# Will this change to a Trainium2 kernel pass its check?

The kernel runs 3 model parts in a row (starcoder3, gmlpb, pe) on the 8 cores of one Trainium2 chip. It is written with Tile and Bass and kept as a source tree under src/, which a build step joins into one file. The check builds it, runs it in the instruction-level simulator with the race detector on, and compares the outputs with a reference. The source before the change passes.

## The change

~~~diff
--- a/src/pe/attend.py
+++ b/src/pe/attend.py
@@ -17,7 +17,7 @@
         bank=bank,
         last=head == HEADS - 1,
     )
-def run(k):
+def run(k, extra):
     m = k.mem
     weights, turned = Ring([f"pe_p{i}" for i in range(3)]), Ring([f"pe_pT{i}" for i in range(3)])
     att, banks = Attention(k, Ring([0, 1]), weights, turned, Ring([2, 3]), m["small"]), Ring([6, 7])
@@ -28,7 +28,8 @@
         parts.group(f"pe_part{t}", m[f"pe_part{t}"][:, cols], pairs, mixed[t])
     def pieces(i):
         t, one = divmod(i - HEADS - 1, HEADS)
-        return [lambda mixed: project(t, one, mixed)] if 0 <= t < TILES else []
+        others = [lambda mixed, work=extra.pop(0): work(banks)] if extra else []
+        return others + ([lambda mixed: project(t, one, mixed)] if 0 <= t < TILES else [])
     def mixed_out(t):
         return m["pe_mix"][:, P * t : P * t + P], k.bank(OUT[t % 2])[:, 0:P]
     def everything():
--- a/src/pe/layer.py
+++ b/src/pe/layer.py
@@ -17,28 +17,27 @@
     y1 = Output(k, "y1", lambda t: m["gm_y"][16 * t : 16 * t + 16, :], 512, k.outs[1][:, :], range(4))
     halves = [m[f"pe_out{j}"] for j in range(COLS)]
     y2 = LastOutput(k, halves, lambda t, cols: m[f"pe_y{cols.start // 512}"][16 * t : 16 * t + 16, :], k.outs[2], range(TILES))
-    with meeting(k, [m["pe_h"][:], *k.rest.buffers(range(3, 5)), y1.all[:]]) as meet:
+    with meeting(k, [m["pe_h"][:], y1.all[:]]) as meet:
         rows.collect(k, 1, lambda: m["gm_x"][:], "gm_y")
         enter.stats(k)
         enter.norm(k)
         meet.gather_turned(m["pe_h"][:], m["pe_h_own"])
-        k.rest.send(meet, range(3, 5))
         y1.send(meet)
-    k.stream.hold(["pe_h"])
-    late_loads(k)
     enter.tables(k)
     for one in (*before, y1):
         one.write()
     k.rest.fill("pe_h")
     qkv.run(k)
     k.rest.fill("pe_qkv")
+    late_loads(k)
     recv = [m[f"pe_recv{t}"][:] for t in range(TILES)]
     high = [k.rest.output(range(2)), k.rest.output(range(2, 5))]
-    with meeting(k, recv + [m["pe_h2"][:], high[0].all[:]]) as meet:
-        high[0].send(meet)
-        attend.run(k)
+    with meeting(k, recv + [m["pe_h2"][:], high[0].all[:], *k.rest.buffers(range(3, 5))]) as meet:
+        k.rest.send(meet, range(3, 5))
+        attend.run(k, k.rest.pieces(2))
         send_parts(k, meet)
         k.rest.fill("pe_parts")
+        high[0].send(meet)
         with section(k, "pe_mid"):
             sums, turns = Ring([0, 1]), Ring([2, 3])
             ready = owned.collect_attention(k, sums)
--- a/src/schedule.py
+++ b/src/schedule.py
@@ -15,8 +15,8 @@
     k.stream, k.side_stream = Stream(k, "sp", k.sp, 12), Stream(k, "act", k.act, 5)
     with k.tc.manual_schedule():
         program(k)
-GAPS = {"upA": 2, "low": 3, "gm_norm": 1, "gm_h": 3, "gm_stats": 3, "gm_parts": 3}
-GAPS |= {"pe_h": 3, "pe_qkv": 2, "pe_parts": 1, "pe_h2": 4}
+GAPS = {"upA": 2, "low": 3, "gm_norm": 1, "gm_h": 2, "gm_stats": 2, "gm_parts": 2}
+GAPS |= {"pe_h": 4, "pe_qkv": 2, "pe_parts": 3, "pe_h2": 5}
 def program(k):
     k.rest = Rest(k, GAPS)
     setup.matrices(k)
--- a/src/starcoder3/layer.py
+++ b/src/starcoder3/layer.py
@@ -36,7 +36,6 @@
     for c in (A, B):
         residual.add_bias(k, c, "b_o")
     q.run(k)
-    k.stream.send([loads.w_down(k, b) for b in range(3)])
 def attention(k):
     m, woven = k.mem, attend.Woven(k)
     outs = [m[f"sc_recv{t}"][:] for t in range(TILES)] + [m[f"sc_h2{c.name}{half}"][:] for c in (A, B) for half in range(2)]
@@ -49,6 +48,8 @@
         woven.extra = [lambda mixed, j=j: sum_piece(mixed, j) for j in range(COLS)]
         woven.run("sc_att2", 1)
         attend.send(k, meet, [2])
+        k.stream.hold(["sc_recv2"])
+        k.stream.send([loads.w_down(k, b) for b in range(3)])
         woven.run("sc_att3", 2)
         residual.norm(k, A)
         woven.run("sc_att4", 1)
--- a/src/starcoder3/rest.py
+++ b/src/starcoder3/rest.py
@@ -38,6 +38,10 @@
                 down.high_rows(k, (A, B)[i // PIECES], 1 + i % PIECES, banks, i % 2)
             banks.over(k)
         self.summed = steps.stop
+    def pieces(self, n):
+        steps = range(self.summed, self.summed + n)
+        self.summed = steps.stop
+        return [lambda banks, i=i: down.high_rows(self.k, (A, B)[i // PIECES], 1 + i % PIECES, banks, True) for i in steps]
     def output(self, tiles):
         k = self.k
         chunk = A if tiles.start < B.first else B
~~~

## Review

The change moves the k.rest.send of range(3, 5), late_loads, high[0].send and the w_down loads, and runs rest pieces inside pe/attend.py. How does src/starcoder3/rest.py count the steps that fill, send and output rely on?

~~~text
$ cat -n src/starcoder3/rest.py | sed -n '1,48p'
1	from src.common.order import Ring, section
2	from src.common.parts import Parts
3	from src.common.root import Output
4	from src.starcoder3 import down
5	from src.starcoder3.config import A, B, COLS, TILES
6	PIECES = COLS - 1
7	class Rest:
8	    def __init__(self, k, gaps):
9	        self.k, self.gaps, self.made, self.sent, self.summed, self.turn = k, gaps, 0, 0, 0, 0
10	    def fill(self, gap):
11	        n = self.gaps[gap]
12	        if not n:
13	            return
14	        k, groups = self.k, range(self.made, min(self.made + n, PIECES * TILES))
15	        if not groups:
16	            return self.sums(n)
17	        self.turn += 1
18	        with section(k, f"sc_rest{self.turn}"):
19	            parts = Parts(k, Ring([6, 7]), ("act",))
20	            for g in groups:
21	                down.group(k, parts, g // PIECES, 1 + g % PIECES)
22	            parts.banks.over(k)
23	        self.made = groups.stop
24	    def buffers(self, tiles):
25	        return [self.k.mem[f"sc_high_recv{t}"][:] for t in tiles]
26	    def send(self, meet, tiles):
27	        assert tiles.stop * PIECES <= self.made
28	        down.send(self.k, meet, "high", tiles)
29	        self.sent = tiles.stop
30	    def sums(self, n):
31	        k, last = self.k, PIECES if self.sent < TILES else 2 * PIECES
32	        steps = range(self.summed, min(self.summed + n, last))
33	        if not steps or self.sent < A.n:
34	            return
35	        with section(k, f"sc_sums{self.summed}"):
36	            banks = Ring([6, 7])
37	            for i in steps:
38	                down.high_rows(k, (A, B)[i // PIECES], 1 + i % PIECES, banks, i % 2)
39	            banks.over(k)
40	        self.summed = steps.stop
41	    def output(self, tiles):
42	        k = self.k
43	        chunk = A if tiles.start < B.first else B
44	        def rows(t):
45	            first = 16 * (t - chunk.first)
46	            return k.mem[f"sc_x1{chunk.name}"][first : first + 16, :]
47	        out = k.outs[0][128 * tiles.start : 128 * tiles.stop, 512:]
48	        return Output(k, f"y0_high{tiles.start}", rows, 512 * COLS, out, tiles, 512)
~~~

In rest.py line 27 the send asserts tiles.stop * PIECES <= made, and lines 31 to 34 bound the sums. Which banks and which tiles does high_rows in src/starcoder3/down.py use?

~~~text
$ cat -n src/starcoder3/down.py | sed -n '1,33p'
1	from src.common.collect import add_parts, shifted
2	from src.starcoder3.config import A, B, CHUNKS, COLS, P, ROWS, UP_BLOCKS
3	def group(k, parts, t, j, ready=None):
4	    m, chunk = k.mem, A if t < B.first else B
5	    hid, at = m[f"sc_hid{chunk.name}"], P * (t - chunk.first)
6	    pairs = [(hid[:, b, at : at + P], m[f"sc_wdown{b}"][:, 512 * j : 512 * j + 512]) for b in range(UP_BLOCKS)]
7	    if j == 0:
8	        parts.group(f"sc_low_part{t}", m[f"sc_low_part{t}"][:], pairs, ready)
9	    else:
10	        out = m[f"sc_high_part{t}"][:, 512 * (j - 1) : 512 * j]
11	        parts.group(f"sc_high_part{t}", out, pairs, ready)
12	def send(k, meet, which, tiles):
13	    for t in tiles:
14	        meet.scatter_rows(k.mem[f"sc_{which}_recv{t}"][:], k.mem[f"sc_{which}_part{t}"][:])
15	def low_rows(k, bank):
16	    m, cols = k.mem, slice(0, 512)
17	    received = [m[f"sc_low_recv{t}"][:] for t in range(5)]
18	    residual = [(shifted(k, c.rows, 16 * c.first, ROWS), m[f"sc_x1{c.name}"][:, cols]) for c in CHUNKS]
19	    psum, summed = add_parts(k, bank, received, ROWS, residual)
20	    k.DVE.wait(summed)
21	    return k.DVE.mark(k.dve.tensor_copy(m["sc_y0"][:], psum))
22	def high_rows(k, chunk, j, banks, on_act):
23	    m, rows, cols, bank = k.mem, chunk.rows, slice(512 * j, 512 * j + 512), banks.take(k.PE)
24	    x1 = m[f"sc_x1{chunk.name}"]
25	    received = [m[f"sc_high_recv{t}"][:, 512 * (j - 1) : 512 * j] for t in chunk.tiles]
26	    residual = m["ident"][0:rows, 0:rows], x1[:, cols]
27	    psum, summed = add_parts(k, bank, received, rows, [residual])
28	    line, copy = (k.ACT, k.act.copy) if on_act else (k.DVE, k.dve.tensor_copy)
29	    line.wait(summed)
30	    point = line.mark(copy(x1[:, cols], psum))
31	    banks.free(point)
32	    return point
33	assert COLS == 6
~~~

down.py lines 5 and 6 read sc_hid of the group's chunk, and each high_rows takes and frees its bank in one step. Where are fill, send, sums, buffers and output of Rest called over the whole of src/, and with which gaps?

~~~text
$ grep -rnE 'rest\.|\.fill\(|GAPS|extra|late_loads|early_loads|\.hold\(|stream\.send|side_stream' src
src/starcoder3/layer.py:14:    k.stream.send([loads.rows(k)])
src/starcoder3/layer.py:15:    k.side_stream.send([loads.affine(k), loads.vectors(k), loads.rotation(k), loads.bias_kv(k)])
src/starcoder3/layer.py:16:    k.stream.send([load for g in range(4) for load in loads.w_kv(k, g)] + [loads.w_q(k, g) for g in range(4)])
src/starcoder3/layer.py:20:    k.stream.send([(name, dmas)] + gm_loads.biases(k))
src/starcoder3/layer.py:32:    k.stream.hold(["sc_h3"])
src/starcoder3/layer.py:33:    k.stream.send(loads.residual(k))
src/starcoder3/layer.py:34:    k.stream.send([loads.w_o(k, h) for h in range(3)] + [loads.w_up(k, g) for g in range(4)])
src/starcoder3/layer.py:39:    k.stream.send([loads.w_down(k, b) for b in range(3)])
src/starcoder3/layer.py:49:        woven.extra = [lambda mixed, j=j: sum_piece(mixed, j) for j in range(COLS)]
src/starcoder3/layer.py:73:    k.stream.hold(["sc_recv4"])
src/starcoder3/layer.py:74:    k.stream.send([loads.w_down(k, b) for b in range(3, UP_BLOCKS)])
src/starcoder3/layer.py:98:        k.rest.fill("upA")
src/starcoder3/layer.py:104:        k.rest.fill("low")
src/starcoder3/attend.py:27:        self.k, self.extra = k, []
src/starcoder3/attend.py:40:        return work + [self.extra.pop(0) for _ in range(min(2, len(self.extra)))]
src/pe/layer.py:8:def early_loads(k):
src/pe/layer.py:9:    k.stream.send([loads.tables(k), loads.w_qkv(k), loads.weights(k, "o"), loads.biases(k)])
src/pe/layer.py:10:def late_loads(k):
src/pe/layer.py:11:    k.stream.send([loads.scales(k), loads.weights(k, "up"), loads.weights(k, "down")])
src/pe/layer.py:20:    with meeting(k, [m["pe_h"][:], *k.rest.buffers(range(3, 5)), y1.all[:]]) as meet:
src/pe/layer.py:25:        k.rest.send(meet, range(3, 5))
src/pe/layer.py:27:    k.stream.hold(["pe_h"])
src/pe/layer.py:28:    late_loads(k)
src/pe/layer.py:32:    k.rest.fill("pe_h")
src/pe/layer.py:34:    k.rest.fill("pe_qkv")
src/pe/layer.py:36:    high = [k.rest.output(range(2)), k.rest.output(range(2, 5))]
src/pe/layer.py:41:        k.rest.fill("pe_parts")
src/pe/layer.py:49:        k.rest.fill("pe_h2")
src/schedule.py:15:    k.stream, k.side_stream = Stream(k, "sp", k.sp, 12), Stream(k, "act", k.act, 5)
src/schedule.py:18:GAPS = {"upA": 2, "low": 3, "gm_norm": 1, "gm_h": 3, "gm_stats": 3, "gm_parts": 3}
src/schedule.py:19:GAPS |= {"pe_h": 3, "pe_qkv": 2, "pe_parts": 1, "pe_h2": 4}
src/schedule.py:21:    k.rest = Rest(k, GAPS)
src/common/collect.py:5:def add_parts(k, bank, received, rows, extra):
src/common/collect.py:7:    pairs = [(picker(k, t, rows), part) for t, part in enumerate(received)] + extra
src/gmlpb/layer.py:14:        k.stream.send(loads.w_in(k, b) + loads.w_out(k, b) + [loads.positions(k, b)])
src/gmlpb/layer.py:15:    k.stream.send(loads.late_biases(k))
src/gmlpb/layer.py:22:    k.rest.fill("gm_norm")
src/gmlpb/layer.py:25:    k.rest.fill("gm_h")
src/gmlpb/layer.py:31:    k.rest.fill("gm_stats")
src/gmlpb/layer.py:38:    k.rest.fill("gm_parts")
(43 lines in all)
~~~

The grep stopped at 40 of 43 lines. What order of layers does src/schedule.py give the program?

~~~text
$ cat -n src/schedule.py | sed -n '1,28p'
1	from src.common import setup
2	from src.common.stream import Stream
3	from src.common.vectors import Vectors
4	from src.gmlpb import layer as gm_layer
5	from src.gmlpb import plan as gm_plan
6	from src.pe import layer as pe_layer
7	from src.pe import plan as pe_plan
8	from src.starcoder3 import layer, plan
9	from src.starcoder3.rest import Rest
10	def run(k):
11	    places = plan.place(k, setup.place(k, plan.S))
12	    gm_plan.place(k, places)
13	    pe_plan.place(k, places)
14	    k.vec = Vectors(k)
15	    k.stream, k.side_stream = Stream(k, "sp", k.sp, 12), Stream(k, "act", k.act, 5)
16	    with k.tc.manual_schedule():
17	        program(k)
18	GAPS = {"upA": 2, "low": 3, "gm_norm": 1, "gm_h": 3, "gm_stats": 3, "gm_parts": 3}
19	GAPS |= {"pe_h": 3, "pe_qkv": 2, "pe_parts": 1, "pe_h2": 4}
20	def program(k):
21	    k.rest = Rest(k, GAPS)
22	    setup.matrices(k)
23	    layer.first_loads(k)
24	    layer.queries(k)
25	    layer.attention(k)
26	    layer.mlp(k)
27	    low = gm_layer.run(k)
28	    pe_layer.run(k, [low])
~~~

How does src/gmlpb/layer.py place the fills, and what else of Rest does it call?

~~~text
$ cat -n src/gmlpb/layer.py | sed -n '1,48p'
1	from src.common.exchange import meeting
2	from src.common.order import section
3	from src.common.root import Output
4	from src.common.setup import turn_vectors, warm
5	from src.gmlpb import features, loads, rows
6	from src.gmlpb.config import ROWS, TILES
7	from src.pe import layer as pe_layer
8	from src.pe.config import SCALE
9	def vectors(k):
10	    with section(k, "gm_vectors"):
11	        turn_vectors(k, 1, 5, scaled=[("pe_b_q", SCALE)])
12	def weights(k):
13	    for b in range(2):
14	        k.stream.send(loads.w_in(k, b) + loads.w_out(k, b) + [loads.positions(k, b)])
15	    k.stream.send(loads.late_biases(k))
16	def buffers(k, b):
17	    m = k.mem
18	    return [m[f"gm_h{b}"][:], m[f"gm_allstats{b}"][:]] + [m[f"gm_recv{b}{t}"][:] for t in range(TILES)]
19	def block(k, b, x, meet, late):
20	    m = k.mem
21	    rows.stats(k, b, x)
22	    k.rest.fill("gm_norm")
23	    rows.turn(k, b, x)
24	    meet.gather(m[f"gm_h{b}"][:], m["gm_h_own"][:], "R q b t -> S q b R t")
25	    k.rest.fill("gm_h")
26	    features.gates(k, b)
27	    stats, all_ = m["gm_stats"][:].rearrange("p t s -> p (t s)"), m[f"gm_allstats{b}"][:]
28	    meet.gather(all_.rearrange("p c t s -> p c (t s)"), stats, "R p f -> S p R f")
29	    late()
30	    features.values(k, b)
31	    k.rest.fill("gm_stats")
32	    warm(k, 6, f"mix{b}")
33	    features.normalize(k, b)
34	    features.mix(k, b)
35	    features.output(k, b)
36	    for t in range(TILES):
37	        meet.scatter_rows(m[f"gm_recv{b}{t}"][:], m[f"gm_part{t}"][:])
38	    k.rest.fill("gm_parts")
39	def run(k):
40	    m = k.mem
41	    low = Output(k, "y0_low", lambda t: m["sc_y0"][16 * t : 16 * t + 16, :], 512, k.outs[0][:, 0:512], range(5))
42	    outs = buffers(k, 0) + buffers(k, 1) + k.rest.buffers(range(3)) + [low.all[:]]
43	    with meeting(k, outs) as meet:
44	        block(k, 0, lambda: m["sc_y0"][0:ROWS, :], meet, lambda: low.send(meet))
45	        pe_layer.early_loads(k)
46	        rows.collect(k, 0, lambda: m["sc_y0"][0:ROWS, :], "gm_x")
47	        block(k, 1, lambda: m["gm_x"][:], meet, lambda: k.rest.send(meet, range(3)))
48	    return low
~~~

gmlpb/layer.py runs block twice. At which offsets does src/starcoder3/plan.py place sc_wdown, sc_high_recv, sc_high_part and the others, and until when?

~~~text
$ cat -n src/starcoder3/plan.py | sed -n '1,75p'
1	from src.common.kern import BF16, F32
2	from src.starcoder3.config import A, B, CHUNKS, COLS, GROUPS, HALF, HEADS, KT, ROWS, TILES, TOKENS, UP_BLOCKS, WIDTH
3	SLOT = 6144
4	RA, RB, RC, RD, RE, RF, S = 0, 31232, 61952, 92672, 129536, 147968, 166400
5	def place(k, s):
6	    at = k.mem.place
7	    weights(at)
8	    first_norm(at)
9	    for i, c in enumerate(CHUNKS):
10	        at(f"sc_x1{c.name}", [c.rows, WIDTH], BF16, s + 6144 * i, ("start", "end"))
11	    s += 12288
12	    at("sc_bias_kv", [1, 512], BF16, s, ("start", "sc_kv"))
13	    places = {"bias0": s, "att": s + 4096, "mix": s + 16640, "h2own": s + 20480, "end": s + 24320}
14	    attention(at, places)
15	    for h in range(2):
16	        at(f"sc_h2A_own{h}", [128, HALF, A.rows], BF16, places["bias0"] + 2048 + 768 * h, ("sc_collectA", "sc_upA"))
17	        own = places["end"] + 3200 if h else places["h2own"] + 2560
18	        at(f"sc_h2B_own{h}", [128, HALF, B.rows], BF16, own, ("sc_collectA", "sc_upA"))
19	        at(f"sc_h2A{h}", [128, 8, HALF, A.rows], BF16, RA + 6400 * h, ("sc_collectA", "sc_upA"))
20	        at(f"sc_h2B{h}", [128, 8, HALF, B.rows], BF16, RA + 12800 + 9216 * h, ("sc_collectA", "sc_upB"))
21	    at("sc_hidA", [128, UP_BLOCKS, 256], BF16, places["att"], ("sc_upA", "gm_1"))
22	    at("sc_hidB", [128, UP_BLOCKS, 384], BF16, places["att"] + 3072, ("sc_upA", "gm_1"))
23	    at("sc_n2A", [A.rows, WIDTH], BF16, RB, ("sc_collectA", "sc_collectA"))
24	    at("sc_n2B", [48, WIDTH], BF16, RB + SLOT, ("sc_collectA", "sc_upA"))
25	    for t in range(TILES):
26	        at(f"sc_part{t}", [128, WIDTH], BF16, RB + SLOT * t, ("sc_att", "sc_att" if t < 2 else "sc_collectA"))
27	        at(f"sc_recv{t}", [128, WIDTH], BF16, RC + SLOT * t, ("sc_att", "sc_collectA"))
28	        at(f"sc_low_part{t}", [128, 512], BF16, RB + SLOT * t, ("sc_upB", "gm_0"))
29	        at(f"sc_low_recv{t}", [128, 512], BF16, RC + SLOT * t, ("sc_upA", "gm_0"))
30	        at(f"sc_high_part{t}", [128, 512 * (COLS - 1)], BF16, RB + SLOT * t + 1024, ("gm_0", "pe_in"))
31	        at(f"sc_high_recv{t}", [128, 512 * (COLS - 1)], BF16, RD + 5120 * t, ("gm_0", "end"))
32	    at("sc_affine", [128, 4, KT], F32, places["end"] + 2560, ("start", "sc_upA"))
33	    at("vec_rows1", [128, 128], BF16, places["end"] + 2944, ("start", "sc_upA"))
34	    at("sc_affine_raw", [128, 4, KT], BF16, RC + 4 * SLOT + 1280, ("start", "sc_ln1"))
35	    at("sc_y0", [ROWS, 512], BF16, places["end"], ("gm_0", "end"))
36	    return places
37	def weights(at):
38	    for g in range(4):
39	        at(f"sc_wk{g}", [128, 6, 256], BF16, RB + SLOT * g, ("start", "sc_kv"))
40	        at(f"sc_wv{g}", [128, 6, 256], BF16, RB + SLOT * g + 3072, ("start", "sc_kv"))
41	        at(f"sc_wq{g}", [128, 6, 384], BF16, RE + 4608 * g, ("start", "sc_q"))
42	        at(f"sc_wup{g}", [128, 6, 768], BF16, RD + 9216 * g, ("start", "sc_upB"))
43	    for h in range(HEADS):
44	        at(f"sc_wo{h}", [128, WIDTH], BF16, RF + SLOT * h, ("start", "sc_collectA"))
45	    for b in range(UP_BLOCKS):
46	        base, first = (RE, "sc_att") if b < 3 else (RF, "sc_upA")
47	        at(f"sc_wdown{b}", [128, WIDTH], BF16, base + SLOT * (b % 3), (first, "gm_1"))
48	def first_norm(at):
49	    at("sc_x", [ROWS, WIDTH], BF16, RC, ("start", "sc_ln1"))
50	    at("sc_n", [ROWS, WIDTH], BF16, RC + SLOT, ("start", "sc_ln1"))
51	    own, all_ = RC + 2 * SLOT, RA
52	    for g, n in enumerate(GROUPS):
53	        at(f"sc_h_own{g}", [128, n, ROWS], BF16, own, ("start", "sc_kv"))
54	        at(f"sc_h{g}", [128, 8, n, ROWS], BF16, all_ + 256 * (g == 3), ("start", "sc_q"))
55	        own, all_ = own + 160 * n, all_ + 1280 * n
56	    at("sc_k_rows", [ROWS, 256], BF16, RC + 2 * SLOT + 3840, ("start", "sc_kv"))
57	    at("sc_k_dup", [128, 8, ROWS], BF16, RC + 2 * SLOT + 4352, ("start", "sc_kv"))
58	    at("sc_v_dup", [ROWS, 8, 128], BF16, RC + 3 * SLOT, ("start", "sc_kv"))
59	    at("sc_rot_raw", [128, 2, TILES, 64], BF16, RC + 3 * SLOT + 2048, ("start", "sc_ln1"))
60	    at("vec_rows0", [128, 128], BF16, RC + 3 * SLOT + 4608, ("start", "sc_q"))
61	    at("sc_k_raw", [128, 8, ROWS], BF16, RC + 4 * SLOT, ("start", "sc_q"))
62	def attention(at, places):
63	    s = places["att"]
64	    at("sc_q", [128, HEADS, TOKENS], BF16, s, ("sc_q", "sc_att"))
65	    at("sc_kT", [128, TOKENS], BF16, s + 3840, ("sc_q", "sc_att"))
66	    at("sc_v", [128, TILES, 128], BF16, s + 5120, ("sc_kv", "sc_att"))
67	    for i in range(3):
68	        at(f"sc_p{i}", [128, 512], BF16, s + 6400 + 1024 * i, ("sc_att", "sc_att"))
69	        at(f"sc_pT{i}", [128, 512], BF16, s + 9472 + 1024 * i, ("sc_att", "sc_att"))
70	        at(f"sc_raw{i}", [128, 384], BF16, s + 6400 + 768 * i, ("sc_q", "sc_q"))
71	    for i in range(4):
72	        at(f"sc_turn{i}", [128, 384], BF16, s + 8704 + 768 * i, ("sc_q", "sc_q"))
73	    at("sc_mix", [128, HEADS, TOKENS], BF16, places["mix"], ("sc_att", "sc_collectA"))
74	    at("sc_cos", [128, TOKENS], BF16, places["h2own"], ("start", "sc_q"))
75	    at("sc_sin", [128, TOKENS], BF16, places["h2own"] + 1280, ("start", "sc_q"))
~~~

Over which of the other tiles does src/pe/plan.py lay the pe tiles, such as the weights that late_loads fills?

~~~text
$ cat -n src/pe/plan.py | sed -n '1,41p'
1	from src.common.kern import BF16, F32
2	from src.pe.config import COLS, KT, ROWS, TILES, TOKENS, UP_BLOCKS, WIDTH
3	from src.starcoder3.plan import RA, RC, RD, RE, RF, SLOT
4	def place(k, places):
5	    at, s = k.mem.place, places["att"]
6	    at("pe_wqkv", [128, KT, 384], BF16, RC, ("gm_1", "pe_in"))
7	    at("pe_wo", [128, 1, WIDTH], BF16, RC + 2 * SLOT, ("gm_1", "pe_att"))
8	    at("pe_wup", [128, KT, 512], BF16, RE + 8192, ("pe_in", "pe_mlp"))
9	    at("pe_wdown", [128, UP_BLOCKS, WIDTH], BF16, RF, ("pe_in", "pe_mlp"))
10	    at("pe_scales", [ROWS, 2, WIDTH], BF16, RF + 8192, ("pe_in", "pe_mlp"))
11	    at("pe_bias", [33, WIDTH], BF16, RC + 2 * SLOT + 2048, ("gm_1", "pe_mlp"))
12	    at("pe_rot_raw", [128, 2, TILES, 32], BF16, RC + 2 * SLOT + 4096, ("gm_1", "pe_in"))
13	    at("pe_rot_wide", [128, 2, TILES, 128], BF16, RC + 2 * SLOT + 4480, ("gm_1", "pe_in"))
14	    at("pe_cos", [128, TOKENS], BF16, RC + 4 * SLOT, ("gm_1", "pe_in"))
15	    at("pe_sin", [128, TOKENS], BF16, RC + 4 * SLOT + 1024, ("gm_1", "pe_in"))
16	    at("pe_n", [ROWS, 512], BF16, places["h2own"], ("pe_in", "pe_in"))
17	    at("pe_h_own", [128, KT, ROWS], BF16, places["h2own"] + 1024, ("pe_in", "pe_in"))
18	    at("pe_h2_own", [128, KT, ROWS], BF16, places["h2own"] + 1792, ("pe_mid", "pe_mid"))
19	    at("pe_h", [128, 8, KT, ROWS], BF16, RA, ("pe_in", "pe_in"))
20	    at("pe_h2", [128, 8, KT, ROWS], BF16, RA + 6144, ("pe_mid", "pe_mlp"))
21	    at("pe_q", [128, TOKENS], BF16, s, ("pe_in", "pe_att"))
22	    at("pe_k", [128, TOKENS], BF16, s + 768, ("pe_in", "pe_att"))
23	    at("pe_v", [128, TILES, 128], BF16, s + 1536, ("pe_in", "pe_att"))
24	    for i in range(3):
25	        at(f"pe_raw{i}", [128, TOKENS], BF16, s + 2304 + 768 * i, ("pe_in", "pe_in"))
26	        at(f"pe_p{i}", [128, TOKENS], BF16, s + 7680 + 768 * i, ("pe_att", "pe_att"))
27	        at(f"pe_pT{i}", [128, TOKENS], BF16, s + 9984 + 768 * i, ("pe_att", "pe_att"))
28	    for i in range(4):
29	        at(f"pe_turn{i}", [128, TOKENS], BF16, s + 4608 + 768 * i, ("pe_in", "pe_in"))
30	    at("pe_mix", [128, TOKENS], BF16, places["mix"], ("pe_att", "pe_att"))
31	    for t in range(TILES):
32	        at(f"pe_part{t}", [128, WIDTH], BF16, RA + 12800 + 2048 * t, ("pe_att", "pe_mlp"))
33	        at(f"pe_recv{t}", [128, WIDTH], BF16, RA + 18944 + 2048 * t, ("pe_att", "pe_mlp"))
34	    at("pe_x4", [ROWS, WIDTH], F32, RA + 25088, ("pe_mid", "pe_mlp"))
35	    at("pe_t", [ROWS, WIDTH], F32, RD + 25600, ("pe_mid", "pe_mlp"))
36	    at("pe_n2", [ROWS, WIDTH], BF16, RD + 29696, ("pe_mid", "pe_mid"))
37	    at("pe_hid", [128, UP_BLOCKS, TOKENS], BF16, places["mix"] + 768, ("pe_mlp", "pe_mlp"))
38	    for j in range(COLS):
39	        at(f"pe_y{j}", [ROWS, 512], BF16, RD + 31744 + 1024 * j, ("pe_mlp", "end"))
40	        at(f"pe_out{j}", [128, TILES, 512], BF16, RA + 3072 * j, ("pe_mlp", "end"))
41	    assert COLS == 2
~~~

The plan lines show sc_hidB (att + 3072) ending at gm_1 while pe_raw and pe_turn live there from pe_in. Hazard one: the groups of the pe_qkv fill may read overwritten hidB. What do the qkv lines write?

~~~text
$ cat -n src/pe/qkv.py | sed -n '1,38p'
1	from src.common.flip import flip
2	from src.common.kern import ACT
3	from src.common.order import Ring, section
4	from src.common.rope import Rotation
5	from src.common.rows import by_tile, natural
6	from src.pe.config import KT, P, SCALE, TILES, TOKENS
7	def product(k, which):
8	    h, w = k.mem["pe_h"], k.mem["pe_wqkv"]
9	    out = k.bank(which)[:, 0:TOKENS]
10	    for kt in range(KT):
11	        moving = natural(h[:, :, kt, :], 0, TILES)
12	        last = k.pe.matmul(by_tile(out), w[:, kt, P * which : P * which + P], moving, start=kt == 0, stop=kt == KT - 1)
13	    return out, k.PE.mark(last)
14	def run(k):
15	    m = k.mem
16	    with section(k, "pe_qkv"):
17	        raws, banks = Ring([f"pe_raw{i}" for i in range(3)]), Ring([3, 4])
18	        rotation = Rotation(k, "pair_turn", raws, [f"pe_turn{i}" for i in range(4)], banks)
19	        cos, sin, begun = m["pe_cos"][:], m["pe_sin"][:], []
20	        for which, (name, scale) in enumerate((("q", SCALE), ("k", 1.0))):
21	            psum, ready = product(k, which)
22	            raw, point = rotation.start(psum, ready, k.vec(f"pe_b_{name}"), scale)
23	            k.over(point, which)
24	            begun.append((name, raw, raws.at, point))
25	            if which:
26	                psum, ready = product(k, 2)
27	                value = m[raws.take(k.ACT)]
28	                k.ACT.wait(ready)
29	                copied = k.ACT.mark(k.act.activation(value[:], psum, ACT.Identity, bias=k.vec("pe_b_v"), scale=1.0))
30	                k.over(copied, 2)
31	        for name, raw, at, point in begun:
32	            raws.at = at
33	            rotation.finish(m[f"pe_{name}"][:], raw, point, cos, sin)
34	        k.PE.wait(copied)
35	        view, turned = flip(k, 5, [value[:, P * i : P * i + P] for i in range(TILES)], m["ident"][:], P)
36	        k.ACT.wait(turned)
37	        k.over(k.ACT.mark(k.act.copy(m["pe_v"][:], view)), 5, "pe_v")
38	        banks.over(k)
~~~

What does src/starcoder3/config.py give for the chunks A and B, and for TILES and COLS, so that the group numbers can be turned into token tiles?

~~~text
$ cat -n src/starcoder3/config.py | sed -n '1,22p'
1	P = 128
2	TOKENS, WIDTH, HIDDEN, CORES = 640, 3072, 6144, 8
3	HEADS, DIM = 3, 128
4	SCALE = 0.088388348
5	KT = WIDTH // P
6	TILES, WINDOW_TILES = 5, 4
7	UP_BLOCKS = HIDDEN // CORES // P
8	GROUPS = (5, 5, 7, 7)
9	HALF = KT // 2
10	COLS = WIDTH // 512
11	ROWS = 16 * TILES
12	class Chunk:
13	    def __init__(self, name, first, n):
14	        self.name, self.first, self.n = name, first, n
15	        self.size, self.rows = P * n, 16 * n
16	        self.tiles = range(first, first + n)
17	        self.cols = slice(P * first, P * first + self.size)
18	        self.at = slice(first, first + n)
19	A, B = Chunk("A", 0, 2), Chunk("B", 2, 3)
20	CHUNKS = (A, B)
21	def group_of(groups):
22	    return [(g, i) for g, n in enumerate(groups) for i in range(n)]
~~~

qkv.py lines 17 and 18 hand pe_raw and pe_turn to Rotation, line 29 writes a pe_raw, and config.py line 19 makes tile 4 part of B. Does the executor or race detector keep a per-tensor state, so that sc_hidB read after pe_raw and pe_turn writes is reported as a bad read?

~~~text
$ grep -rnE '(shadow.?init|init.?shadow|[Rr]ead of (stale|uninit|memory)|[Ss]tale.?read|[Cc]heck_(init|read)|belongs? to (a|an)(other|)|reinterpret|read.*(uninit|no longer|was not|other tensor)|tensor.*(overwrote|took|reused))' lib/concourse
(library or docs, not printed)
~~~

lib/concourse/bass_interp_rust.pyi line 462 was pointed to; it says a switch, on unless set otherwise, makes a read of unwritten or foreign bytes raise. What does the switch cover around that line?

~~~text
$ cat -n lib/concourse/bass_interp_rust.pyi | sed -n '440,490p'
(library or docs, not printed)
~~~

The stub lines 461 to 463 say that by default a read must find bytes written last through the tensor being read. Are pe_raw and pe_turn used over their full width in src/common/rope.py, so that columns 256 to 383 of each block of sc_hidB are overwritten by the qkv section?

~~~text
$ cat -n src/common/rope.py | sed -n '1,25p'
1	from src.common.kern import ACT, OP
2	class Rotation:
3	    def __init__(self, k, turn, raws, temps, banks):
4	        self.k, self.turn, self.raws, self.temps, self.banks = k, turn, raws, temps, banks
5	    def start(self, psum, ready, bias, scale):
6	        k = self.k
7	        raw = k.mem[self.raws.take(k.ACT)][:, 0 : psum.shape[-1]]
8	        k.ACT.wait(ready)
9	        return raw, k.ACT.mark(k.act.activation(raw, psum, ACT.Identity, bias=bias, scale=scale))
10	    def finish(self, out, raw, ready, cos, sin, view=lambda ap: ap):
11	        k, n = self.k, cos.shape[-1]
12	        bank = k.bank(self.banks.take(k.PE))[:, 0:n]
13	        k.PE.wait(ready)
14	        turned = k.PE.mark(k.pe.matmul(view(bank), k.mem[self.turn][:], raw, start=True, stop=True))
15	        self.temps = self.temps[2:] + self.temps[:2]
16	        t1, t2 = (k.mem[self.temps[i]][:, 0:n] for i in range(2))
17	        k.DVE.wait(ready)
18	        k.DVE.mark(k.dve.tensor_tensor(view(t1), raw, view(cos), OP.mult))
19	        k.DVE.wait(turned)
20	        free = k.DVE.mark(k.dve.tensor_tensor(t2, bank, sin, OP.mult))
21	        k.DVE.wait_own()
22	        self.banks.free(free)
23	        done = k.DVE.mark(k.dve.tensor_tensor(out, t1, t2, OP.add))
24	        self.raws.free([turned, free], self.raws.at)
25	        return done
~~~

rope.py and qkv.py overwrite sc_hidB. Left open are the hold on sc_recv2 inside the meeting and the bodies of add_parts and Output. Does the check stop at sc_hidB?

## Verdict

1. The change cuts gm_h, gm_stats and gm_parts from 3 to 2, raises pe_h to 4. gmlpb/layer.py runs block twice. Groups made before pe: 2 + 3 + 2 x (1 + 2 + 2 + 2) = 19, formerly 2 + 3 + 2 x (1 + 3 + 3 + 3) = 25, all of PIECES * TILES.
2. pe_h now makes groups 19 to 22, pe_qkv groups 23 and 24, after qkv.run. The assert of rest.py line 27 holds: 5 + 7 + 1 + 2 = 15 for range(3), 25 for range(3, 5).
3. Groups 23 and 24 belong to tile 4, chunk B: down.py lines 5 and 6 read sc_hidB columns 256 to 383 of six blocks.
4. sc_hidB covers att + 3072 to att + 7680 and lives until gm_1 (plan.py line 22). pe_raw covers att + 2304 to 4608, pe_turn 4608 to 7680, from pe_in. Formerly the last group preceded pe_in; now it does not.
5. qkv.py lines 20 to 33 and rope.py lines 7 to 23 fill pe_raw and pe_turn first. The read of sc_hidB then finds foreign bytes, which the shadow memory raises on by default (bass_interp_rust.pyi lines 461 to 463).
6. sc_wdown: late_loads moved behind pe_qkv, so the weights survive. sc_high_part lies in RB, where pe/plan.py places nothing.
7. Open: the sc_recv2 hold inside the meeting, add_parts and Output; weighed as likely harmless.

Forecast: bad read.

## The check

~~~text
tile_stack_starcoder3_gmlpb_pe.py: 51 modules, 1763 lines
E   concourse.bass_interp.WorkerFailure: Worker process crashed during simulation: 1 (exit code 1), 2 (exit code 1), 3 (exit code 1), 4 (exit code 1), 5 (exit code 1), 6 (exit code 1), 7 (exit code 1), 8 (exit code 1)
E   Worker 1 raised RuntimeError: Attempt to read data for sbuf tensor timed_kernel/sc_hidB_180 (id: 91) accessed memory that's potentially conflicting with
E     - timed_kernel/pe_raw1_293 (debug: Some(OpDebugInfo(OpDebugInfoData { op_name: None, tensorizer_id: None, filename: Some("tile_stack_starcoder3_gmlpb_pe.py"), lineno: Some(31), bass_funcname: Some("common_arena__Arena.place"), kernel_name: Some("test_tile_stack_starcoder3_gmlpb_pe:timed_kernel"), 
E    [len(self.mem_ids) = 228]
E   caused by RuntimeError: in instruction I-7947: OpDebugInfo(OpDebugInfoData { op_name: None, tensorizer_id: None, filename: Some("tile_stack_starcoder3_gmlpb_pe.py"), lineno: Some(189), bass_funcname: Some("common_parts__Parts.group"), kernel_name: Some("test_tile_stack_starcoder3_gmlpb_pe:timed_kernel"), 
E   (The other workers' errors are in this exception's `raised`, and on stderr.)
1 failed
~~~

## Finding the cause

The output answers that the check does stop at sc_hidB: the read meets bytes of pe_raw1 in Parts.group. The cause lies in the groups after qkv.run. If all six remaining groups ran in the pe_h gap, does src/gmlpb/plan.py lay any tile over sc_hidB or sc_wdown from pe_in on?

~~~text
$ cat -n src/gmlpb/plan.py | sed -n '1,43p'
1	from src.common.kern import BF16, F32
2	from src.gmlpb.config import KT, OWN, ROWS, TILES
3	from src.starcoder3.plan import RA, RB, RC, RD, SLOT
4	def place(k, places):
5	    at, end = k.mem.place, places["end"]
6	    for b in range(2):
7	        last = f"gm_{b}"
8	        slot, wide, small = RC + SLOT * b + 1024, RC + SLOT * (2 + b) + 1024, RC + SLOT * 4 + 1024
9	        at(f"gm_wg{b}", [128, KT, OWN], BF16, slot, ("sc_upA", last))
10	        at(f"gm_wv{b}", [128, KT, OWN], BF16, slot + 1536, ("sc_upA", last))
11	        at(f"gm_wout{b}0", [128, 512], BF16, slot + 3072, ("sc_upA", last))
12	        at(f"gm_wout{b}1", [64, 512], BF16, slot + 4096, ("sc_upA", last))
13	        at(f"gm_wposT{b}", [128, TILES, 512], BF16, wide, ("sc_upA", last))
14	        at(f"gm_c{b}1", [64, 512], BF16, wide + 4096, ("sc_upA", last))
15	        at(f"gm_c{b}0", [128, 512], BF16, small + 1024 * b, ("sc_upA", last))
16	        at(f"gm_rowsum{b}", [1, 512], BF16, small + 2048 + 1024 * b, ("sc_upA", "gm_1"))
17	        at(f"gm_wpos{b}", [128, TILES, 512], BF16, RB + SLOT * (3 + b) + 1024, ("sc_upA", "sc_upB"))
18	    for b in range(2):
19	        at(f"gm_bg{b}", [1, OWN], BF16, end + 1024 + 384 * b, ("start", "gm_1"))
20	        at(f"gm_bs{b}", [1, OWN], BF16, end + 1792 + 384 * b, ("start", "gm_1"))
21	        at(f"gm_bo{b}", [1, 512], BF16, places["bias0"] + 1024 * b, ("sc_upA", "gm_1"))
22	        at(f"gm_wperm{b}", [128, TILES, 512], BF16, RB + SLOT * (0 if b == 0 else 2) + 1024, ("sc_upA", "sc_upB"))
23	        at(f"gm_bp{b}", [1, 512], BF16, RB + SLOT * (3 + b) + 5120, ("sc_upA", "sc_upB"))
24	    low, high = RA, RA + 12800
25	    at("gm_h0", [128, KT, 8, ROWS], BF16, low, ("gm_0", "gm_1"))
26	    at("gm_h1", [128, KT, 8, ROWS], BF16, RD + 25600, ("gm_0", "gm_1"))
27	    at("gm_v", [128, TILES, OWN], BF16, low + 4096, ("gm_0", "gm_1"))
28	    at("gm_n", [128, TILES, OWN], BF16, low + 5632, ("gm_0", "gm_1"))
29	    at("gm_u0", [128, 512], BF16, low + 7168, ("gm_0", "gm_1"))
30	    at("gm_u1", [64, 512], BF16, low + 8192, ("gm_0", "gm_1"))
31	    at("gm_z0", [128, 512], BF16, low + 9216, ("gm_0", "gm_1"))
32	    at("gm_z1", [64, 512], BF16, low + 10240, ("gm_0", "gm_1"))
33	    at("gm_stats", [128, TILES, 6], F32, low + 11264, ("gm_0", "gm_1"))
34	    at("gm_allstats0", [128, 8, TILES, 6], F32, low + 11360, ("gm_0", "gm_1"))
35	    at("gm_allstats1", [128, 8, TILES, 6], F32, RD + 33792, ("gm_0", "gm_1"))
36	    at("gm_x", [ROWS, 512], F32, high, ("gm_0", "gm_1"))
37	    at("gm_rows_n", [ROWS, 512], BF16, high + 2048, ("gm_0", "gm_1"))
38	    at("gm_h_own", [128, KT, ROWS], BF16, high + 3072, ("gm_0", "gm_1"))
39	    for t in range(TILES):
40	        at(f"gm_part{t}", [128, 512], BF16, high + 3584 + 1024 * t, ("gm_0", "gm_1"))
41	        at(f"gm_recv0{t}", [128, 512], BF16, high + 7680 + 1024 * t, ("gm_0", "gm_1"))
42	        at(f"gm_recv1{t}", [128, 512], BF16, RD + 29696 + 1024 * t, ("gm_0", "gm_1"))
43	    at("gm_y", [ROWS, 512], BF16, high + 16384, ("gm_1", "end"))
~~~

Where does Output in src/common/root.py place its gathered rows, what does its send read, and on which queue does its write run?

~~~text
$ cat -n src/common/root.py | sed -n '1,23p'
1	from src.common.kern import BF16
2	class Output:
3	    def __init__(self, k, name, rows, width, out, tiles, first=0):
4	        self.k, self.rows, self.out, self.tiles, self.first = k, rows, out, tiles, first
5	        self.all = k.nc.dram_tensor(name, [len(tiles), 8, 16, width], BF16)
6	    def send(self, meet):
7	        pieces = [(lambda r, i=i: self.all[i, r], self.rows(t)) for i, t in enumerate(self.tiles)]
8	        meet.to_root(self.all[:], pieces)
9	    def write(self):
10	        rows = self.all[:].rearrange("t r p f -> (t r p) f")[:, self.first :]
11	        self.k.sp.dma_start(out=self.out, in_=rows, cond=self.k.pid == 0)
12	class LastOutput:
13	    def __init__(self, k, buffers, rows, out, tiles):
14	        self.k, self.buffers, self.rows, self.out, self.tiles = k, buffers, rows, out, tiles
15	    def send(self, meet, i):
16	        buffer, width = self.buffers[i], self.buffers[i].shape[-1]
17	        cols = slice(width * i, width * i + width)
18	        pieces = [(lambda r, t=t: buffer[16 * r : 16 * r + 16, t, :], self.rows(t, cols)) for t in self.tiles]
19	        meet.to_root(buffer[:], pieces)
20	    def write(self, i):
21	        buffer, width = self.buffers[i], self.buffers[i].shape[-1]
22	        out = self.out.rearrange("(t q) f -> q t f", q=128)[:, :, width * i : width * i + width]
23	        self.k.sp.dma_start(out=out, in_=buffer[:], cond=self.k.pid == 0)
~~~

Which memory do enter.stats, enter.norm and enter.tables in src/pe/enter.py write before the pe_h gap?

~~~text
$ cat -n src/pe/enter.py | sed -n '1,34p'
1	from src.common.flip import affine_copy, flip
2	from src.common.norm_rows import center_scale, row_stats
3	from src.common.order import section
4	from src.pe.config import HEADS, KT, P, ROWS, TILES
5	def stats(k):
6	    with section(k, "pe_stats"):
7	        small = k.mem["small"]
8	        stats_ = small[:, 0:6].rearrange("p (n s) -> p n s", s=6)
9	        row_stats(k, k.mem["gm_y"][0:ROWS, :], stats_, small[:, 48:50])
10	def norm(k):
11	    m = k.mem
12	    with section(k, "pe_in"):
13	        (ready,) = center_scale(k, m["pe_n"][:], m["gm_y"][0:ROWS, :], m["small"][:, 48:50], None)
14	        k.PE.wait(ready)
15	        view, turned = flip(k, 0, [m["pe_n"][:, P * i : P * i + P] for i in range(4)], m["ident"][:], ROWS)
16	        k.DVE.wait(turned)
17	        for i in range(KT):
18	            out = m["pe_h_own"][:, i, :]
19	            point = affine_copy(k, False, out, view[:, i % 4, :], k.vec("pe_g_a", i), k.vec("pe_b_a", i))
20	        k.over(point, 0, "pe_h_own")
21	def tables(k):
22	    m = k.mem
23	    with section(k, "pe_tables"):
24	        for i, name in enumerate(("pe_cos", "pe_sin")):
25	            wide = m["pe_rot_wide"][:, i]
26	            for h in range(HEADS):
27	                for w in range(2):
28	                    raw = m["pe_rot_raw"][:, i]
29	                    point = k.DVE.mark(k.dve.tensor_copy(wide[:, :, 64 * h + w : 64 * h + 64 : 2], raw))
30	            k.PE.wait(point)
31	            view, turned = flip(k, 6 + i, [wide[:, t, :] for t in range(TILES)], m["ident"][:], P)
32	            k.ACT.wait(turned)
33	            done = k.ACT.mark(k.act.copy(m[name][:].rearrange("p (t q) -> p t q", q=P), view))
34	            k.over(done, 6 + i, name)
~~~

The enter lines write, among others, pe_n, pe_h_own, pe_rot_wide, pe_cos and pe_sin, and none of these lies in sc_hidB's bytes. Which operands does add_parts in src/common/collect.py read, and does it register the bank that the rest pieces take?

~~~text
$ cat -n src/common/collect.py | sed -n '1,10p'
1	def picker(k, t, rows):
2	    return k.mem["pick"][:, 128 - 16 * t : 128 - 16 * t + rows]
3	def shifted(k, count, shift, rows):
4	    return k.mem["wide"][0:count, 128 - shift : 128 - shift + rows]
5	def add_parts(k, bank, received, rows, extra):
6	    psum = k.bank(bank)[0:rows, :]
7	    pairs = [(picker(k, t, rows), part) for t, part in enumerate(received)] + extra
8	    for i, (w, m) in enumerate(pairs):
9	        last = k.pe.matmul(psum, w, m, start=i == 0, stop=i == len(pairs) - 1)
10	    return psum, k.PE.mark(last)
~~~

add_parts reads the picker matrices, the received parts and the extra pairs, and its caller hands it the bank. Which stages does the source declare and in which order, as used by the lives in the plans?

~~~text
$ grep -rnE . src/stages.py
1:STAGES = """start sc_ln1 sc_kv sc_q sc_att sc_collectA sc_upA sc_upB gm_0 gm_1
2:pe_in pe_att pe_mid pe_mlp end""".split()
3:WHEN = {name: i for i, name in enumerate(STAGES)}
~~~

Does the attention of src/common/attention.py use banks or engine waits that the rest pieces in pe_att, on banks 6 and 7, could meet?

~~~text
$ cat -n src/common/attention.py | sed -n '1,54p'
1	from src.common.flip import flip
2	from src.common.softmax import exponent, scale_rows
3	class Tile:
4	    def __init__(self, query, keys, masks, value, n, out, bank, last):
5	        self.query, self.keys, self.masks, self.value, self.n = query, keys, masks, value, n
6	        self.out, self.bank, self.last = out, bank, last
7	class Attention:
8	    def __init__(self, k, scores, weights, turned, banks, small):
9	        self.k, self.scores, self.weights, self.turned, self.banks, self.small = k, scores, weights, turned, banks, small
10	        self.count, self.out_credit = 0, {}
11	    def begin(self, tile):
12	        k, width, keys = self.k, 128 * tile.n, tile.keys()
13	        scores = k.bank(self.scores.take(k.PE))[:, 0:width]
14	        view = scores if len(keys.shape) == 2 else scores.rearrange("q (t c p) -> q t c p", c=8, p=16)
15	        last = k.pe.matmul(view, tile.query(), keys, start=True, stop=not tile.masks)
16	        for i, (at, mask) in enumerate(tile.masks):
17	            cols = scores[:, 128 * at : 128 * at + 128]
18	            last = k.pe.matmul(cols, k.mem["ident"][:], k.mem[mask][:], start=False, stop=i == len(tile.masks) - 1)
19	        tile.slot, at = self.count % len(self.weights.buffers), 2 * (self.count % 8)
20	        self.count += 1
21	        top, tile.total = self.small[:, at : at + 1], lambda: self.small[:, at + 1 : at + 2]
22	        free = self.weights.credit[tile.slot]
23	        tile.exp = exponent(k, self.p(tile), scores, top, tile.total(), k.PE.mark(last), free)
24	        self.scores.free(tile.exp)
25	    def p(self, tile):
26	        return self.k.mem[self.weights.buffers[tile.slot]][:, 0 : 128 * tile.n]
27	    def middle(self, tile):
28	        tile.scaled = scale_rows(self.k, self.p(tile), tile.total(), tile.exp)
29	    def turn(self, tile, on_act):
30	        k, p = self.k, self.p(tile)
31	        bank = self.banks.take(k.PE)
32	        k.PE.wait(tile.scaled)
33	        blocks = [p[:, 128 * j : 128 * j + 128] for j in range(tile.n)]
34	        view, turned = flip(k, bank, blocks, k.mem["ident"][:], 128)
35	        self.weights.credit[tile.slot] = turned
36	        line, copy = (k.ACT, k.act.copy) if on_act else (k.DVE, k.dve.tensor_copy)
37	        tile.turned = self.turned.take(line)
38	        tile.turned_at = self.turned.at
39	        line.wait(turned)
40	        tile.ready = line.mark(copy(self.pT(tile), view))
41	        self.banks.free(tile.ready)
42	    def pT(self, tile):
43	        return self.k.mem[tile.turned][:, 0 : 128 * tile.n].rearrange("p (n w) -> p n w", w=128)
44	    def product(self, tile):
45	        k, pT = self.k, self.pT(tile)
46	        k.PE.wait(tile.ready, self.out_credit.get(tile.bank))
47	        for j in range(tile.n):
48	            last = k.pe.matmul(tile.out(), tile.value(j), pT[:, j, :], start=j == 0, stop=j == tile.n - 1)
49	        tile.done = k.PE.mark(last)
50	        self.turned.credit[tile.turned_at] = tile.done
51	        return tile.done
52	    def over(self):
53	        for ring in (self.scores, self.weights, self.turned, self.banks):
54	            ring.over(self.k)
~~~

What tensors do the late loads of src/pe/loads.py name?

~~~text
$ cat -n src/pe/loads.py | sed -n '1,21p'
1	from src.pe.config import P, ROWS, WIDTH
2	def vectors(k):
3	    return [("pe_" + name, "pe_" + name) for name in ("g_a", "b_a", "g_m", "b_m", "b_q", "b_k", "b_v", "b_up")]
4	def biases(k):
5	    out = k.mem["pe_bias"]
6	    return "pe_bias", [(out[32 * i : 32 * i + 1, :], k.ins["pe_" + n][:].unsqueeze(0)) for i, n in enumerate(("b_o", "b_down"))]
7	def scales(k):
8	    out, pairs = k.mem["pe_scales"], []
9	    for i, name in enumerate(("ls_a", "ls_m")):
10	        pairs.append((out[:, i, :], k.ins["pe_" + name][:].unsqueeze(0).to_broadcast([ROWS, WIDTH])))
11	    return "pe_scales", pairs
12	def tiles(dram):
13	    return dram.rearrange("(k p) f -> p k f", p=P)
14	def w_qkv(k):
15	    out = k.mem["pe_wqkv"]
16	    return "pe_wqkv", [(out[:, :, P * i : P * i + P], tiles(k.ins[f"pe_w_{name}"])) for i, name in enumerate("qkv")]
17	def weights(k, name):
18	    return f"pe_w{name}", [(k.mem[f"pe_w{name}"][:], tiles(k.ins[f"pe_w_{name}"]))]
19	def tables(k):
20	    out = k.mem["pe_rot_raw"]
21	    return "pe_rot_raw", [(out[:, i], k.ins["pe_" + n].rearrange("(i p) d -> p i d", p=P)) for i, n in enumerate(("cos", "sin"))]
~~~

stages.py puts gm_1 before pe_in; from pe_in on, no tile of the printed plans in sc_hidB's bytes is written before qkv.run, root.py line 5 puts gathered output in DRAM, and pe/attend.py hands Attention the rings of banks 0 to 3. late_loads sends only the scales and the up and down weights. Does moving both late groups into the pe_h gap cure the read?

The message names a read of sc_hidB that meets bytes written through pe_raw1, raised in Parts.group. The changed GAPS leave 19 groups made before pe, since gm_h, gm_stats and gm_parts give 2 instead of 3 in each of two blocks. The pe_h gap makes groups 19 to 22. The pe_qkv gap makes 23 and 24, tile 4, behind qkv.run in src/pe/layer.py. Group 23 reads sc_hidB at block 0, columns 256 to 383, which is att + 3072 + 512 to att + 3072 + 767. src/pe/plan.py line 25 puts pe_raw1 at att + 3072 to att + 3839, and src/pe/qkv.py fills it first. The GAPS lines of the change set it off. With six groups in pe_h, all 25 precede qkv.run.

~~~diff
--- a/src/schedule.py
+++ b/src/schedule.py
@@ -16,7 +16,7 @@
     with k.tc.manual_schedule():
         program(k)
 GAPS = {"upA": 2, "low": 3, "gm_norm": 1, "gm_h": 2, "gm_stats": 2, "gm_parts": 2}
-GAPS |= {"pe_h": 4, "pe_qkv": 2, "pe_parts": 3, "pe_h2": 5}
+GAPS |= {"pe_h": 6, "pe_qkv": 0, "pe_parts": 3, "pe_h2": 5}
 def program(k):
     k.rest = Rest(k, GAPS)
     setup.matrices(k)
~~~

The kernel likely passes: groups 19 to 24 run before qkv.run touches pe_raw and pe_turn, the send of tiles 3 and 4 finds 25 groups made, and the sums are made as 2 in pe_att, 3 in pe_parts and 5 in pe_h2.

~~~text
tile_stack_starcoder3_gmlpb_pe.py: 51 modules, 1763 lines
Relative error of output 0 in the simulator: 5.283e-03
Relative error of output 1 in the simulator: 7.853e-03
Relative error of output 2 in the simulator: 8.304e-03
1 passed
~~~

## Why

In src/schedule.py the change lowered gm_h, gm_stats and gm_parts from 3 to 2, so 19 of the 25 high groups of Rest were made before pe. The pe_h gap made four more, and the pe_qkv gap made groups 23 and 24 after qkv.run. Both read sc_hidB for tile 4, in bytes where src/pe/plan.py lays pe_raw and pe_turn, which qkv.run fills. The run raised on a read of sc_hidB conflicting with pe_raw1, in Parts.group. Setting pe_h to 6 and pe_qkv to 0, with the rest of the change kept, passed. That patch moved both groups together, so the runs do not isolate either.

The source before the change and the version that passed had every group reading sc_hidB ahead of qkv.run; the version that failed had two behind it.

Read before the verdict: src/starcoder3/rest.py:1-48, src/starcoder3/down.py:1-33, src/schedule.py:1-28, src/gmlpb/layer.py:1-48, src/starcoder3/plan.py:1-75, src/pe/plan.py:1-41, src/pe/qkv.py:1-38, src/starcoder3/config.py:1-22, lib/concourse/bass_interp_rust.pyi:440-490, src/common/rope.py:1-25.
